# Will this change to a Trainium2 kernel pass its check?

The kernel runs 3 model parts in a row (nemotron, olmoe, olmo) on the 8 cores of one Trainium2 chip. It is written with Tile and Bass and kept as a source tree under src/, which a build step joins into one file. The check builds it, runs it in the instruction-level simulator with the race detector on, and compares the outputs with a reference. The source before the change passes.

## The change

~~~diff
--- a/src/common/rope.py
+++ b/src/common/rope.py
@@ -1,16 +1,16 @@
 from src.common.types import ALU
-def load_rows(nc, dst, cos, sin):
-    half = cos.shape[1]
+def load_rows(queue, dst, cos, sin):
     for i, src in enumerate((cos, sin)):
-        for j in range(2):
-            nc.scalar.dma_start(out=dst[:, i, j * half : (j + 1) * half], in_=src)
+        queue.dma_start(out=dst[:, i, :], in_=src)
 def tables(nc, arena, consts, cos_sin, cs, half):
     bank = arena.bank(name="tables")
     at = 0
     for rows in cs:
         t = rows.shape[0]
         for i in range(2):
-            nc.tensor.matmul(bank[0 : 2 * half, i * 256 + at : i * 256 + at + t], lhsT=rows[:, i, :], rhs=consts.ident[0:t, 0:t], start=True, stop=True)
+            for j in range(2):
+                out = bank[j * half : (j + 1) * half, i * 256 + at : i * 256 + at + t]
+                nc.tensor.matmul(out, lhsT=rows[:, i, :], rhs=consts.ident[0:t, 0:t], start=True, stop=True)
         at += t
     if 2 * half < 128:
         nc.vector.memset(cos_sin[:, 0, :], 1.0)
--- a/src/common/vectors.py
+++ b/src/common/vectors.py
@@ -1,10 +1,10 @@
 from src.common.transpose import to_columns
 from src.common.types import BF
-def load(kit, rows, vectors):
+def load(queue, rows, vectors):
     at = 0
     for v in vectors:
         n = v.shape[0] // 128
-        kit.nc.scalar.dma_start(out=rows[at : at + n, :], in_=v.rearrange("(j p) -> j p", p=128))
+        queue.dma_start(out=rows[at : at + n, :], in_=v.rearrange("(j p) -> j p", p=128))
         at += n
     return at
 def columns(kit, rows, count, gain, gain_b=None):
--- a/src/nemotron/plan.py
+++ b/src/nemotron/plan.py
@@ -14,8 +14,8 @@
         "n_rows": ((128,), BF, s, s),
         "n_gain": ((54,), F32, s, s + 3),
         "n_gain_b": ((54,), BF, s, s + 3),
-        "n_cs0": ((2, 64), BF, s, s),
-        "n_cs1": ((2, 64), BF, s, s),
+        "n_cs0": ((2, 32), BF, s, s),
+        "n_cs1": ((2, 32), BF, s, s),
         "n_cos_sin": ((2, T), BF, s, s + 2),
         "n_bn0": ((6, 6), F32, s, s),
         "n_bn1": ((6, 6), F32, s, s),
--- a/src/nemotron/start.py
+++ b/src/nemotron/start.py
@@ -5,7 +5,7 @@
 from src.nemotron.config import BLOCKS, HALF, T, TILES
 def gains(kit, st):
     rows = kit.arena.place("n_rows")
-    n = vectors.load(kit, rows, [kit.ins["nemotron_" + name] for name in ("g_a", "b_a", "g_m", "b_m")])
+    n = vectors.load(kit.nc.scalar, rows, [kit.ins["nemotron_" + name] for name in ("g_a", "b_a", "g_m", "b_m")])
     st.gain, st.gain_b = kit.arena.place("n_gain"), kit.arena.place("n_gain_b")
     vectors.columns(kit, rows, n, st.gain, st.gain_b)
 def load(kit, st):
@@ -14,10 +14,11 @@
     st.own = [kit.arena.place(f"n_own{i}") for i in range(2)]
     for i, (t0, n) in enumerate(TILES):
         nc.sync.dma_start(out=st.x[i][0:n, :], in_=x[t0 : t0 + n, :])
-        nc.scalar.dma_start(out=st.own[i][0:n, :], in_=x[t0 : t0 + n, bass.ds(kit.pid * 384, 384)])
+    for i, (t0, n) in enumerate(TILES):
+        nc.sync.dma_start(out=st.own[i][0:n, :], in_=x[t0 : t0 + n, bass.ds(kit.pid * 384, 384)])
     cs = [kit.arena.place(f"n_cs{i}") for i in range(2)]
     for i, (t0, n) in enumerate(TILES):
-        rope.load_rows(nc, cs[i][0:n], kit.ins["nemotron_cos"][t0 : t0 + n, :], kit.ins["nemotron_sin"][t0 : t0 + n, :])
+        rope.load_rows(nc.scalar, cs[i][0:n], kit.ins["nemotron_cos"][t0 : t0 + n, :], kit.ins["nemotron_sin"][t0 : t0 + n, :])
     st.cs = [cs[i][0:n] for i, (_, n) in enumerate(TILES)]
 def turn(kit, st):
     nc = kit.nc
--- a/src/olmo/plan.py
+++ b/src/olmo/plan.py
@@ -8,7 +8,7 @@
     return {"olmo_" + k: v for k, v in spec.items()}
 def tiles(s):
     return {
-        "o_rows": ((128,), BF, s - 12, s - 12),
+        "o_rows": ((128,), BF, s - 12, s - 10),
         "o_gain": ((10,), F32, s - 12, s + 5),
         "o_qkv": ((6, B), BF, s, s + 2),
         "o_qsq": ((4, B), BF, s, s + 1),
--- a/src/olmo/start.py
+++ b/src/olmo/start.py
@@ -1,16 +1,18 @@
 from src.common import vectors
 from src.common.types import ALU, BF
 from src.olmo.config import CHUNK, HALF, PAIRS
-def set_up(kit, st):
+def load(kit, st):
     nc, a, ins = kit.nc, kit.arena, kit.ins
-    rows = a.place("o_rows")
-    n = vectors.load(kit, rows, [ins["olmo_" + name] for name in ("g_qn", "g_kn", "g_a2", "g_m2")])
+    st.rows = a.place("o_rows")
+    n = vectors.load(nc.sync, st.rows, [ins["olmo_" + name] for name in ("g_qn", "g_kn", "g_a2", "g_m2")])
     for i, name in enumerate(("cos", "sin")):
         for j in range(2):
-            nc.scalar.dma_start(out=rows[n + i : n + i + 1, j * HALF : (j + 1) * HALF], in_=ins["olmo_" + name][:, :])
-    st.gain = a.place("o_gain")
-    vectors.columns(kit, rows, n + 2, st.gain)
-    nc.vector.tensor_scalar(st.gain[0:HALF, 9:10], st.gain[0:HALF, 9:10], -1.0, None, op0=ALU.mult)
+            nc.sync.dma_start(out=st.rows[n + i : n + i + 1, j * HALF : (j + 1) * HALF], in_=ins["olmo_" + name][:, :])
+    st.count = n + 2
+def set_up(kit, st):
+    st.gain = kit.arena.place("o_gain")
+    vectors.columns(kit, st.rows, st.count, st.gain)
+    kit.nc.vector.tensor_scalar(st.gain[0:HALF, 9:10], st.gain[0:HALF, 9:10], -1.0, None, op0=ALU.mult)
 def keys(kit, st):
     nc, a = kit.nc, kit.arena
     for i in range(PAIRS // CHUNK):
--- a/src/olmoe/plan.py
+++ b/src/olmoe/plan.py
@@ -8,12 +8,12 @@
     return {"olmoe_" + k: v for k, v in spec.items()}
 def tiles(s):
     return {
-        "e_rows": ((128,), BF, s - 6, s - 6),
+        "e_rows": ((128,), BF, s - 6, s - 4),
         "e_gain": ((22,), F32, s - 6, s + 3),
-        "e_cs": ((2, 128), BF, s - 6, s - 6),
+        "e_cs": ((2, 64), BF, s - 6, s - 4),
         "e_cos_sin": ((2, T), BF, s - 6, s + 2),
-        "e_gates": ((EXPERTS,), BF, s - 6, s - 6),
-        "e_diag": ((EXPERTS, T), BF, s - 6, s - 6),
+        "e_gates": ((EXPERTS,), BF, s - 6, s - 4),
+        "e_diag": ((EXPERTS, T), BF, s - 6, s - 4),
         "e_gate_rows": ((EXPERTS, T), F32, s - 6, s + 4),
         "e_xg": ((BLOCKS, T), BF, s, s + 1),
         "e_xsq": ((BLOCKS, T), BF, s, s),
--- a/src/olmoe/start.py
+++ b/src/olmoe/start.py
@@ -3,19 +3,19 @@
 from src.common.norms import rstd
 from src.common.types import ALU
 from src.olmoe.config import BLOCKS, D, EXPERTS, HALF, OWN, T
+def load(kit, st):
+    nc, a, ins = kit.nc, kit.arena, kit.ins
+    st.rows, st.cs, st.gates = a.place("e_rows"), a.place("e_cs"), a.place("e_gates")
+    st.count = vectors.load(nc.sync, st.rows, [ins["olmoe_" + name] for name in ("g_a", "g_qn", "g_kn", "g_m")])
+    rope.load_rows(nc.sync, st.cs[:], ins["olmoe_cos"][:, :], ins["olmoe_sin"][:, :])
+    nc.sync.dma_start(out=st.gates[:], in_=ins["olmoe_gates"][:, :])
 def set_up(kit, st):
-    nc, a, ins = kit.nc, kit.arena, kit.ins
-    rows = a.place("e_rows")
-    n = vectors.load(kit, rows, [ins["olmoe_" + name] for name in ("g_a", "g_qn", "g_kn", "g_m")])
-    st.gain = a.place("e_gain")
-    vectors.columns(kit, rows, n, st.gain)
-    cs, st.cos_sin = a.place("e_cs"), a.place("e_cos_sin")
-    rope.load_rows(nc, cs[:], ins["olmoe_cos"][:, :], ins["olmoe_sin"][:, :])
-    rope.tables(nc, a, kit.consts, st.cos_sin, [cs[:]], HALF)
-    gates, diag, st.gate_rows = a.place("e_gates"), a.place("e_diag"), a.place("e_gate_rows")
-    nc.scalar.dma_start(out=gates[:], in_=ins["olmoe_gates"][:, :])
+    nc, a = kit.nc, kit.arena
+    st.gain, st.cos_sin, st.gate_rows, diag = a.place("e_gain"), a.place("e_cos_sin"), a.place("e_gate_rows"), a.place("e_diag")
+    vectors.columns(kit, st.rows, st.count, st.gain)
+    rope.tables(nc, a, kit.consts, st.cos_sin, [st.cs[:]], HALF)
     for e in range(EXPERTS):
-        nc.gpsimd.tensor_scalar(diag[:, e, :], kit.consts.ident[:], gates[:, e : e + 1], None, op0=ALU.mult)
+        nc.gpsimd.tensor_scalar(diag[:, e, :], kit.consts.ident[:], st.gates[:, e : e + 1], None, op0=ALU.mult)
     bank = a.bank(name="gates")
     nc.tensor.matmul(bank[:], lhsT=kit.consts.ones[:], rhs=diag[:].rearrange("p e t -> p (e t)"), start=True, stop=True)
     nc.vector.tensor_copy(st.gate_rows[:].rearrange("p e t -> p (e t)"), bank[:])
--- a/src/schedule.py
+++ b/src/schedule.py
@@ -51,9 +51,11 @@
             stream.pump()
         n_start.run(kit, n)
         n_qkv.run(kit, n)
+        e_start.load(kit, e)
+        o_start.load(kit, o)
+        n_attend.run(kit, n)
         e_start.set_up(kit, e)
         o_start.set_up(kit, o)
-        n_attend.run(kit, n)
         n_out.run(kit, n)
         n_up.run(kit, n)
         n_down.run(kit, n)
~~~

## Review

The change moves loads onto other DMA queues, stretches plan lifetimes and reorders src/schedule.py. Which files make up the source tree, so that the placement, queue and wait code can be found?

~~~text
$ wc -l src/*
    1 src/NAME
  206 src/build.py
   32 src/common/arena.py
   36 src/common/consts.py
   17 src/common/exchange.py
   12 src/common/kit.py
    5 src/common/layernorm.py
   16 src/common/linear.py
    7 src/common/norms.py
   25 src/common/rope.py
   41 src/common/section.py
   12 src/common/softmax.py
   75 src/common/stream.py
    8 src/common/transpose.py
   13 src/common/types.py
   15 src/common/vectors.py
    3 src/common/weights.py
    8 src/main.py
   61 src/nemotron/attend.py
   12 src/nemotron/config.py
   18 src/nemotron/down.py
   24 src/nemotron/hand_over.py
   37 src/nemotron/out.py
   70 src/nemotron/plan.py
   20 src/nemotron/qkv.py
   58 src/nemotron/start.py
   35 src/nemotron/up.py
   11 src/olmo/config.py
   20 src/olmo/finish.py
   27 src/olmo/mix.py
   45 src/olmo/mlp.py
   25 src/olmo/out.py
   70 src/olmo/plan.py
   21 src/olmo/qkv.py
   44 src/olmo/scores.py
   32 src/olmo/start.py
   41 src/olmoe/attend.py
    9 src/olmoe/config.py
   50 src/olmoe/experts.py
   21 src/olmoe/hand_over.py
   22 src/olmoe/out.py
   63 src/olmoe/plan.py
   24 src/olmoe/qkv.py
   34 src/olmoe/start.py
   79 src/schedule.py
 1505 total
~~~

The listing shows a small tree with src/common/arena.py at 32 lines and three plan files. How does the arena turn a plan entry such as e_rows or o_rows into an SBUF address, and how does bank() pick a PSUM bank?

~~~text
$ cat -n src/common/arena.py | sed -n '1,32p'
1	from src.common.types import BF, F32, size_of
2	BANK = 2048
3	BANKS = 8
4	class Arena:
5	    def __init__(self, tc, pool, psum, tiles, fixed):
6	        self.tc, self.pool, self.psum, self.tiles = tc, pool, psum, tiles
7	        self.at, self.top = lay_out(tiles, fixed)
8	    def place(self, name, parts=128):
9	        free, dtype, _, _ = self.tiles[name]
10	        return self.pool.tile([parts, *free], dtype, name=name, tag=name, bufs=1, offset=self.at[name])
11	    def bank(self, dtype=F32, name="bank"):
12	        return self.psum.tile([128, BANK // size_of(dtype)], dtype, name=name, tag="bank")
13	def bytes_of(free, dtype):
14	    n = size_of(dtype)
15	    for f in free:
16	        n *= f
17	    return -(-n // 64) * 64
18	def lay_out(tiles, fixed):
19	    at, top, placed = {}, fixed, []
20	    order = sorted(tiles, key=lambda n: (-(tiles[n][3] - tiles[n][2]), -bytes_of(*tiles[n][:2])))
21	    for name in order:
22	        free, dtype, born, dies = tiles[name]
23	        size, spot = bytes_of(free, dtype), fixed
24	        rivals = sorted((at[o], at[o] + bytes_of(*tiles[o][:2])) for o in placed if tiles[o][2] <= dies and born <= tiles[o][3])
25	        for low, high in rivals:
26	            if spot + size <= low:
27	                break
28	            spot = max(spot, high)
29	        at[name] = spot
30	        placed.append(name)
31	        top = max(top, spot + size)
32	    return at, top
~~~

The same listing gives src/schedule.py 79 lines, and the change moves set_up behind n_attend there. In what order do the sections run, and what is the step value s passed to each plan?

~~~text
$ cat -n src/schedule.py | sed -n '1,79p'
1	from types import SimpleNamespace
2	from concourse.mybir import EngineType
3	from src.common import consts
4	from src.common.arena import Arena
5	from src.common.kit import Kit
6	from src.common.section import Sections
7	from src.common.stream import SLOT, Stream
8	from src.common.types import BF
9	from src.nemotron import attend as n_attend
10	from src.nemotron import down as n_down
11	from src.nemotron import hand_over as n_hand_over
12	from src.nemotron import out as n_out
13	from src.nemotron import plan as n_plan
14	from src.nemotron import qkv as n_qkv
15	from src.nemotron import start as n_start
16	from src.nemotron import up as n_up
17	from src.olmo import finish as o_finish
18	from src.olmo import mix as o_mix
19	from src.olmo import mlp as o_mlp
20	from src.olmo import out as o_out
21	from src.olmo import plan as o_plan
22	from src.olmo import qkv as o_qkv
23	from src.olmo import scores as o_scores
24	from src.olmo import start as o_start
25	from src.olmoe import attend as e_attend
26	from src.olmoe import experts as e_experts
27	from src.olmoe import hand_over as e_hand_over
28	from src.olmoe import out as e_out
29	from src.olmoe import plan as e_plan
30	from src.olmoe import qkv as e_qkv
31	from src.olmoe import start as e_start
32	SLOTS = 19
33	FIRST = {"nemotron": 0, "olmoe": 7, "olmo": 13}
34	def program(tc, ins, outs):
35	    nc = tc.nc
36	    plan = consts.tiles(0, 99) | n_plan.tiles(FIRST["nemotron"]) | e_plan.tiles(FIRST["olmoe"]) | o_plan.tiles(FIRST["olmo"])
37	    plan |= {"x_1": ((8, 576), BF, 6, 9), "x_2": ((8, 256), BF, 12, 17)}
38	    with (
39	        tc.tile_pool(name="arena", bufs=1) as pool,
40	        tc.psum_pool(name="psum", bufs=8) as psum,
41	        tc.manual_schedule(engines={EngineType.PE, EngineType.SP}),
42	    ):
43	        arena = Arena(tc, pool, psum, plan, SLOTS * SLOT * 2)
44	        stream = Stream(tc, pool, SLOTS)
45	        kit = Kit(tc, nc, ins, outs, arena, consts.Consts(nc, arena), stream, Sections(tc, stream), nc.partition_id())
46	        loads = n_plan.loads(ins) + e_plan.loads(ins)
47	        stream.plan(loads + o_plan.loads(ins), [name for name, _ in loads] + o_plan.freed())
48	        n, e, o = SimpleNamespace(), SimpleNamespace(), SimpleNamespace()
49	        n_start.load(kit, n)
50	        with kit.sections("fill"):
51	            stream.pump()
52	        n_start.run(kit, n)
53	        n_qkv.run(kit, n)
54	        e_start.set_up(kit, e)
55	        o_start.set_up(kit, o)
56	        n_attend.run(kit, n)
57	        n_out.run(kit, n)
58	        n_up.run(kit, n)
59	        n_down.run(kit, n)
60	        x_1 = arena.place("x_1")
61	        n_hand_over.run(kit, n, x_1[:])
62	        e_start.run(kit, e, x_1[:].rearrange("p r (m t) -> p (r m) t", m=3))
63	        n_hand_over.store(kit, x_1[:])
64	        e_qkv.run(kit, e)
65	        e_attend.run(kit, e)
66	        e_out.run(kit, e)
67	        e_experts.run(kit, e)
68	        o_start.keys(kit, o)
69	        x_2 = arena.place("x_2")
70	        e_hand_over.run(kit, e, x_2[:])
71	        e_hand_over.store(kit, x_2[:])
72	        x = x_2[:].rearrange("p r (m t) -> p (r m) t", m=2)[:, :, 0:48]
73	        o.x = x_2
74	        o_qkv.run(kit, o, x)
75	        o_scores.run(kit, o)
76	        o_mix.run(kit, o)
77	        o_out.run(kit, o)
78	        o_mlp.run(kit, o, x)
79	        o_finish.run(kit, o)
~~~

The arena gives each tile a planned byte offset by lifetime, bank() draws from a pool of 8, and PE and SP are under manual_schedule. Where does src/common/stream.py issue its weight loads, and on which engine do they wait for a slot?

~~~text
$ cat -n src/common/stream.py | sed -n '1,75p'
1	from collections import deque
2	from src.common.types import BF
3	SLOT = 4096
4	def count(free):
5	    n = 1
6	    for f in free:
7	        n *= f
8	    return n
9	class Entry:
10	    def __init__(self, name, parts):
11	        self.name, self.parts = name, parts
12	        assert sum(count(free) for _, free in parts) <= SLOT, name
13	        self.slot = self.after = self.freed = self.section = self.level = None
14	class Stream:
15	    def __init__(self, tc, pool, slots):
16	        self.tc, self.nc = tc, tc.nc
17	        self.tiles = [pool.tile([128, SLOT], BF, name=f"ring{i}", tag=f"ring{i}", bufs=1, offset=2 * SLOT * i) for i in range(slots)]
18	        self.sems = [tc.alloc_semaphore(f"loaded{i}") for i in range(slots)]
19	        self.section, self.order, self.entries, self.issued = None, [], {}, 0
20	    def plan(self, loads, freed):
21	        self.order = [Entry(name, parts) for name, parts in loads]
22	        self.entries = {e.name: e for e in self.order}
23	        assert sorted(freed) == sorted(self.entries)
24	        free, later = deque((s, None) for s in range(len(self.tiles))), deque(freed)
25	        for e in self.order:
26	            if not free:
27	                gone = self.entries[later.popleft()]
28	                assert gone.slot is not None, f"the ring is full at {e.name}, before {gone.name} is loaded"
29	                free.append((gone.slot, gone))
30	            e.slot, e.after = free.popleft()
31	    def open(self, section):
32	        self.section, self.raised, self.read = section, dict.fromkeys(range(len(self.tiles)), 0), {}
33	    def close(self, section):
34	        for s, n in self.raised.items():
35	            if n:
36	                section.done.setdefault((self.sems[s], n), []).append(self.tiles[s])
37	        for s, token in self.read.items():
38	            section.finished(token, self.tiles[s])
39	        self.section = None
40	    def pump(self):
41	        while self.issued < len(self.order):
42	            e = self.order[self.issued]
43	            if e.after is not None and e.after.freed is None:
44	                break
45	            if e.parts:
46	                self.issue(e)
47	            self.issued += 1
48	    def issue(self, e):
49	        if e.after is not None and e.after.section is self.section:
50	            self.section.wait("sp", e.after.freed)
51	        for (src, _), dst in zip(e.parts, self.views(e)):
52	            self.nc.sync.dma_start(out=dst, in_=src).then_inc(self.sems[e.slot], 16)
53	        self.raised[e.slot] += 16 * len(e.parts)
54	        e.section, e.level = self.section, self.raised[e.slot]
55	    def views(self, e):
56	        out, at = [], 0
57	        for _, free in e.parts:
58	            v = self.tiles[e.slot][:, at : at + count(free)]
59	            out.append(v.rearrange("p (a b) -> p a b", a=free[0]) if len(free) == 2 else v)
60	            at += count(free)
61	        return out
62	    def take(self, name):
63	        e = self.entries[name]
64	        assert e.level is not None, f"{name} is not issued before it is taken"
65	        if e.section is self.section:
66	            self.nc.tensor.wait_ge(self.sems[e.slot], e.level)
67	        return self.views(e)
68	    def kept(self, name):
69	        return self.tiles[self.entries[name].slot]
70	    def end(self, name, ins):
71	        e = self.entries[name]
72	        e.freed, e.section = self.section.mark("pe", ins), self.section
73	        self.read[e.slot] = e.freed
74	        self.pump()
75	        return e.freed
~~~

The change halves n_cs0 and n_cs1 and leaves other nemotron entries alone. Which tiles does src/nemotron/plan.py keep alive through steps 0 to 6, where the stretched entries must fit?

~~~text
$ cat -n src/nemotron/plan.py | sed -n '1,70p'
1	from src.common.types import ALL, BF, F32
2	from src.common.weights import rows
3	from src.nemotron.config import BLOCKS, FF, HEADS, OWN, T, WIDE
4	def shards():
5	    cols = (None, ALL)
6	    spec = {"w_q": cols, "w_k": cols, "w_v": cols, "w_o": cols, "w_up": cols, "w_down": (ALL, None), "g_m": (ALL,), "b_m": (ALL,)}
7	    return {"nemotron_" + k: v for k, v in spec.items()}
8	def tiles(s):
9	    return {
10	        "n_x0": ((3072,), BF, s, s + 1),
11	        "n_x1": ((3072,), BF, s, s + 1),
12	        "n_own0": ((384,), BF, s, s + 3),
13	        "n_own1": ((384,), BF, s, s + 3),
14	        "n_rows": ((128,), BF, s, s),
15	        "n_gain": ((54,), F32, s, s + 3),
16	        "n_gain_b": ((54,), BF, s, s + 3),
17	        "n_cs0": ((2, 64), BF, s, s),
18	        "n_cs1": ((2, 64), BF, s, s),
19	        "n_cos_sin": ((2, T), BF, s, s + 2),
20	        "n_bn0": ((6, 6), F32, s, s),
21	        "n_bn1": ((6, 6), F32, s, s),
22	        "n_mv": ((2, 2), F32, s, s),
23	        "n_diag": ((2, 2, 128), F32, s, s),
24	        "n_stat_a": ((2, T), F32, s, s + 1),
25	        "n_xg": ((BLOCKS, WIDE), BF, s, s + 1),
26	        "n_cols_a": ((5, 2), F32, s + 1, s + 1),
27	        "n_cols_m": ((FF, 2), F32, s + 4, s + 4),
28	        "n_t1": ((5, T), F32, s + 1, s + 2),
29	        "n_qkv": ((5, T), BF, s + 1, s + 2),
30	        "n_v": ((2, 128), BF, s + 2, s + 2),
31	        "n_rot": ((4, T), BF, s + 2, s + 2),
32	        "n_tmp": ((4, T), BF, s + 2, s + 2),
33	        "n_s0": ((HEADS, 128), F32, s + 2, s + 2),
34	        "n_s1": ((HEADS, T), F32, s + 2, s + 2),
35	        "n_small0": ((9,), F32, s + 2, s + 2),
36	        "n_small1": ((9,), F32, s + 2, s + 2),
37	        "n_p0": ((HEADS, 128), BF, s + 2, s + 2),
38	        "n_p1": ((HEADS, T), BF, s + 2, s + 2),
39	        "n_pt0": ((HEADS, T), BF, s + 2, s + 2),
40	        "n_pt1": ((HEADS, 64), BF, s + 2, s + 2),
41	        "n_mix": ((HEADS, T), BF, s + 2, s + 3),
42	        "n_mixes": ((8, HEADS, T), BF, s + 2, s + 3),
43	        "n_x_mid": ((OWN, T), F32, s + 3, s + 6),
44	        "n_sq": ((OWN, T), F32, s + 3, s + 4),
45	        "n_send": ((OWN, WIDE), BF, s + 3, s + 4),
46	        "n_sums": ((2, T), F32, s + 3, s + 4),
47	        "n_all": ((8, OWN, WIDE), BF, s + 3, s + 4),
48	        "n_all_sums": ((2, T), F32, s + 3, s + 4),
49	        "n_stat_m": ((3, T), F32, s + 4, s + 4),
50	        "n_u1": ((FF, T), F32, s + 4, s + 5),
51	        "n_hid": ((FF, T), BF, s + 4, s + 5),
52	        "n_part": ((BLOCKS, T), BF, s + 5, s + 6),
53	        "n_parts": ((8, OWN, T), BF, s + 5, s + 6),
54	        "n_y": ((OWN, T), BF, s + 6, s + 7),
55	        "n_out": ((3072,), BF, s + 6, s + 8),
56	        "n_out1": ((3072,), BF, s + 6, s + 8),
57	    }
58	def loads(ins):
59	    w = {k: ins["nemotron_w_" + k] for k in ("q", "k", "v", "o", "up", "down")}
60	    out = []
61	    for i in range(4):
62	        out.append((f"n_qkv{i}", [rows(w[x], 6 * i, 6) for x in "qkv"]))
63	    for i in range(3):
64	        out.append((f"n_o{i}", [rows(w["o"], 8 * i, 8)]))
65	    for third in range(3):
66	        for i in range(3):
67	            out.append((f"n_up{third}{i}", [rows(w["up"], 8 * i, 8, third * 384, third * 384 + 384)]))
68	    for core in range(8):
69	        out.append((f"n_down{core}", [rows(w["down"], 0, 9, core * 384, core * 384 + 384)]))
70	    return out
~~~

The change writes the rope rows once and runs two matmuls per row tile and table with output partitions starting at j times half. How does the rest of src/common/rope.py read the bank afterwards?

~~~text
$ cat -n src/common/rope.py | sed -n '1,25p'
1	from src.common.types import ALU
2	def load_rows(nc, dst, cos, sin):
3	    half = cos.shape[1]
4	    for i, src in enumerate((cos, sin)):
5	        for j in range(2):
6	            nc.scalar.dma_start(out=dst[:, i, j * half : (j + 1) * half], in_=src)
7	def tables(nc, arena, consts, cos_sin, cs, half):
8	    bank = arena.bank(name="tables")
9	    at = 0
10	    for rows in cs:
11	        t = rows.shape[0]
12	        for i in range(2):
13	            nc.tensor.matmul(bank[0 : 2 * half, i * 256 + at : i * 256 + at + t], lhsT=rows[:, i, :], rhs=consts.ident[0:t, 0:t], start=True, stop=True)
14	        at += t
15	    if 2 * half < 128:
16	        nc.vector.memset(cos_sin[:, 0, :], 1.0)
17	        nc.vector.memset(cos_sin[:, 1, :], 0.0)
18	    nc.vector.tensor_copy(cos_sin[0 : 2 * half, 0, :], bank[0 : 2 * half, 0:at])
19	    nc.vector.tensor_scalar(cos_sin[0:half, 1, :], bank[0:half, 256 : 256 + at], -1.0, None, op0=ALU.mult)
20	    nc.vector.tensor_copy(cos_sin[half : 2 * half, 1, :], bank[half : 2 * half, 256 : 256 + at])
21	def rotate(nc, out, q, swapped, cos, sin, tmp):
22	    shape = list(q.shape)
23	    nc.vector.tensor_tensor(tmp, swapped, sin.unsqueeze(1).broadcast_to(shape), op=ALU.mult)
24	    nc.vector.tensor_tensor(out, q, cos.unsqueeze(1).broadcast_to(shape), op=ALU.mult)
25	    nc.vector.tensor_tensor(out, out, tmp, op=ALU.add)
~~~

Plan sizes depend on named constants such as T, EXPERTS, BLOCKS, OWN and B in the config files. What values does src/nemotron/config.py give to T, BLOCKS and OWN?

~~~text
$ grep -rnE '^[A-Z_0-9, ]+ = |\(\(.*(BF|F32), born, dies|\(\(.*, (BF|F32), ' src
src/nemotron/config.py:1:NAME = "nemotron"
src/nemotron/config.py:2:T = 192
src/nemotron/config.py:3:TILES = ((0, 128), (128, 64))
src/nemotron/config.py:4:D = 3072
src/nemotron/config.py:5:BLOCKS = 24
src/nemotron/config.py:6:OWN = 3
src/nemotron/config.py:7:HEADS = 3
src/nemotron/config.py:8:HALF = 32
src/nemotron/config.py:9:FF = 9
src/nemotron/config.py:10:SCALE = 0.088388348
src/nemotron/config.py:11:WIDE = T + 2
src/nemotron/config.py:12:UP_PER = 2
src/nemotron/plan.py:10:        "n_x0": ((3072,), BF, s, s + 1),
src/nemotron/plan.py:11:        "n_x1": ((3072,), BF, s, s + 1),
src/nemotron/plan.py:12:        "n_own0": ((384,), BF, s, s + 3),
src/nemotron/plan.py:13:        "n_own1": ((384,), BF, s, s + 3),
src/nemotron/plan.py:14:        "n_rows": ((128,), BF, s, s),
src/nemotron/plan.py:15:        "n_gain": ((54,), F32, s, s + 3),
src/nemotron/plan.py:16:        "n_gain_b": ((54,), BF, s, s + 3),
src/nemotron/plan.py:17:        "n_cs0": ((2, 64), BF, s, s),
src/nemotron/plan.py:18:        "n_cs1": ((2, 64), BF, s, s),
src/nemotron/plan.py:19:        "n_cos_sin": ((2, T), BF, s, s + 2),
src/nemotron/plan.py:20:        "n_bn0": ((6, 6), F32, s, s),
src/nemotron/plan.py:21:        "n_bn1": ((6, 6), F32, s, s),
src/nemotron/plan.py:22:        "n_mv": ((2, 2), F32, s, s),
src/nemotron/plan.py:23:        "n_diag": ((2, 2, 128), F32, s, s),
src/nemotron/plan.py:24:        "n_stat_a": ((2, T), F32, s, s + 1),
src/nemotron/plan.py:25:        "n_xg": ((BLOCKS, WIDE), BF, s, s + 1),
src/nemotron/plan.py:26:        "n_cols_a": ((5, 2), F32, s + 1, s + 1),
src/nemotron/plan.py:27:        "n_cols_m": ((FF, 2), F32, s + 4, s + 4),
src/nemotron/plan.py:28:        "n_t1": ((5, T), F32, s + 1, s + 2),
src/nemotron/plan.py:29:        "n_qkv": ((5, T), BF, s + 1, s + 2),
src/nemotron/plan.py:30:        "n_v": ((2, 128), BF, s + 2, s + 2),
src/nemotron/plan.py:31:        "n_rot": ((4, T), BF, s + 2, s + 2),
src/nemotron/plan.py:32:        "n_tmp": ((4, T), BF, s + 2, s + 2),
src/nemotron/plan.py:33:        "n_s0": ((HEADS, 128), F32, s + 2, s + 2),
src/nemotron/plan.py:34:        "n_s1": ((HEADS, T), F32, s + 2, s + 2),
src/nemotron/plan.py:35:        "n_small0": ((9,), F32, s + 2, s + 2),
src/nemotron/plan.py:36:        "n_small1": ((9,), F32, s + 2, s + 2),
src/nemotron/plan.py:37:        "n_p0": ((HEADS, 128), BF, s + 2, s + 2),
(198 lines in all)
~~~

The schedule places the constants for steps 0 to 99 at the base of the arena. What are the constants in src/common/consts.py, and which engine writes ident, which the new matmuls read?

~~~text
$ cat -n src/common/consts.py | sed -n '1,36p'
1	from concourse.masks import make_causal_mask, make_identity
2	from src.common.types import BF, F32, MASKED
3	def tiles(first, last):
4	    return {
5	        "ident_f": ((128,), F32, first, last),
6	        "ident": ((128,), BF, first, last),
7	        "ones_f": ((128,), F32, first, last),
8	        "ones": ((128,), BF, first, last),
9	        "causal": ((128,), F32, first, last),
10	        "causal_tail": ((192,), F32, first, last),
11	        "eps": ((2,), F32, first, last),
12	        "swap_64": ((128,), BF, first, last),
13	        "swap_32": ((128,), BF, first, last),
14	    }
15	class Consts:
16	    def __init__(self, nc, arena):
17	        self.ident_f, self.ident = arena.place("ident_f"), arena.place("ident")
18	        self.ones_f, self.ones = arena.place("ones_f"), arena.place("ones")
19	        self.causal, self.causal_tail = arena.place("causal"), arena.place("causal_tail")
20	        self.swap_64, self.swap_32 = arena.place("swap_64"), arena.place("swap_32")
21	        eps = arena.place("eps")
22	        nc.vector.memset(eps[:, 0:1], 1e-05)
23	        nc.vector.memset(eps[:, 1:2], 1e-06)
24	        self.eps_5, self.eps_6 = eps[:, 0:1], eps[:, 1:2]
25	        make_identity(nc, self.ident_f[:])
26	        nc.vector.tensor_copy(self.ident[:], self.ident_f[:])
27	        nc.vector.memset(self.ones_f[:], 1.0)
28	        nc.vector.memset(self.ones[:], 1.0)
29	        make_causal_mask(nc, self.causal[:], mask_val=MASKED)
30	        nc.gpsimd.memset(self.causal_tail[:, 0:128], 0.0)
31	        nc.gpsimd.tensor_copy(self.causal_tail[0:64, 128:192], self.causal[0:64, 0:64])
32	        for swap, n in ((self.swap_64, 64), (self.swap_32, 32)):
33	            nc.vector.tensor_copy(swap[:, 0:n], self.ident[:, n : 2 * n])
34	            nc.vector.tensor_copy(swap[:, n : 2 * n], self.ident[:, 0:n])
35	            if 2 * n < 128:
36	                nc.vector.tensor_copy(swap[:, 2 * n :], self.ident[:, 2 * n :])
~~~

Which docs lines state how manual_schedule, offset tiles and done= order waits?

~~~text
$ grep -rnE 'tc\.manual_schedule|done=\{|`done=|offset=N' docs
(library or docs, not printed)
~~~

The grep pointed to 02-tile.md lines 135 to 194: does manual order still get data waits?

~~~text
$ cat -n docs/trainium-docs/programming-models/02-tile.md | sed -n '132,206p'
(library or docs, not printed)
~~~

The grep also pointed to 02-tile.md line 48, which covers tiles at hand-set offsets. What does it require of the writes and reads of overlapping tiles?

~~~text
$ cat -n docs/trainium-docs/programming-models/02-tile.md | sed -n '24,64p'
(library or docs, not printed)
~~~

The new loads store st.rows, st.cs, st.gates and st.count in the shared namespaces, and set_up turns the rows to columns through vectors.columns. Does another line reassign or use these names, and what are T and HALF for olmoe?

~~~text
$ grep -rnE 'st\.(rows|cs|gates|count)\b|^(T|HALF|EXPERTS|OWN|B|D|PAIRS|CHUNK)\b.*=|partition_id|to_columns' src
src/nemotron/config.py:2:T = 192
src/nemotron/config.py:4:D = 3072
src/nemotron/config.py:6:OWN = 3
src/nemotron/config.py:8:HALF = 32
src/nemotron/start.py:21:    st.cs = [cs[i][0:n] for i, (_, n) in enumerate(TILES)]
src/nemotron/start.py:58:    rope.tables(nc=kit.nc, arena=kit.arena, consts=kit.consts, cos_sin=st.cos_sin, cs=st.cs, half=HALF)
src/schedule.py:45:        kit = Kit(tc, nc, ins, outs, arena, consts.Consts(nc, arena), stream, Sections(tc, stream), nc.partition_id())
src/common/transpose.py:1:def to_columns(nc, out, rows, ident):
src/common/vectors.py:1:from src.common.transpose import to_columns
src/common/vectors.py:12:    to_columns(kit.nc, bank[:, 0:count], rows[0:count, :], kit.consts.ident)
src/olmoe/config.py:1:T = 128
src/olmoe/config.py:2:D = 2048
src/olmoe/config.py:4:OWN = 2
src/olmoe/config.py:6:EXPERTS = 4
src/olmoe/config.py:8:HALF = 64
src/olmo/config.py:1:B = 48
src/olmo/config.py:2:D = 2048
src/olmo/config.py:4:OWN = 2
src/olmo/config.py:6:PAIRS = HEADS * B
src/olmo/config.py:8:CHUNK = 16
src/olmo/config.py:10:HALF = 64
~~~

st.rows, st.cs, st.gates and st.count reach no src/ line outside the changed functions except nemotron's own st.cs; T is 128 and HALF 64 for olmoe. 02-tile.md says manual order still gets data waits, and the first write to an offset tile is held back until any tile written before it on the same bytes is used for the last time. Does the changed kernel pass its check?

## Verdict

1. The change moves loads from scalar to SP, splits olmo and olmoe start into load and set_up around n_attend, stretches lives to step 3, and doubles rope rows by two matmuls.
2. Memory: arena.py 18-32 worked out by hand, in bytes above fixed. e_diag lands at 8064-9088, n_cos_sin at 9088-9856, e_rows, e_cs, o_rows and e_gates at 9856-10688, n_xg at 10688-20032, n_mix at 10688-11840 (n_xg dies at 1). n_cs0 and n_cs1 take 8064-8320, dead after step 0, before e_diag. Live tiles do not overlap. The highest end, n_hid at 48384-51840, is the same with the old plan, so overflow is closed.
3. SP order: manual_schedule fixes it. The new loads stand after n_qkv's refills, on bytes with no step 0 tenant, so they wait for no later work.
4. PE order: set_up follows n_attend and waits for loads already issued. n_out follows. The order is closed for PE and SP.
5. Semaphores: stream.py 52 increments slot semaphores; plain loads do not. Tile adds data waits.
6. Matmul: outputs start at partition 0 and at 32 (nemotron) or 64 (olmoe), lhsT at row 0. Both halves copied in rope.py 18-20 are written.
7. Whether kit.pid works on SP is open; it likely works on all engines. That risk weighs most, and it likely comes out well.

Forecast: passes.

## The check

~~~text
tile_stack_nemotron_olmoe_olmo.py: 43 modules, 1348 lines
Relative error of output 0 in the simulator: 4.843e-03
Relative error of output 1 in the simulator: 5.624e-03
Relative error of output 2 in the simulator: 7.382e-03
1 passed
~~~

## What the pass rests on

The changed kernel passed with relative errors of 4.843e-03, 5.624e-03 and 7.382e-03. With the duplicate row loads gone, src/common/rope.py rests on the loop that runs two matmuls per row tile and table to fill both halves of the bank. Does the check notice when the second half is not written?

The loop over j in tables replaces the duplicated columns that load_rows used to write. It guards the copies from bank[half : 2 * half], which read partitions that no other line of tables writes. With one pass, partitions from 32 to 63 for nemotron and from 64 to 127 for olmoe keep whatever an earlier bank left there or nothing at all, so the vector copies into cos_sin should read PSUM bytes not last written through this tile, and the read check should stop the run.

~~~diff
--- a/src/common/rope.py
+++ b/src/common/rope.py
@@ -8,7 +8,7 @@
     for rows in cs:
         t = rows.shape[0]
         for i in range(2):
-            for j in range(2):
+            for j in range(1):
                 out = bank[j * half : (j + 1) * half, i * 256 + at : i * 256 + at + t]
                 nc.tensor.matmul(out, lhsT=rows[:, i, :], rhs=consts.ident[0:t, 0:t], start=True, stop=True)
         at += t
~~~

Bad read: the simulator likely stops at the vector copy from the tables bank in src/common/rope.py for nemotron, with an uninitialized or potentially conflicting read of partitions 32 to 63.

~~~text
tile_stack_nemotron_olmoe_olmo.py: 43 modules, 1348 lines
E   concourse.bass_interp.WorkerFailure: Worker process crashed during simulation: 1 (exit code 1), 2 (exit code 1), 3 (exit code 1), 4 (exit code 1), 5 (exit code 1), 6 (exit code 1), 7 (exit code 1), 8 (exit code 1)
E   Worker 1 raised RuntimeError: Attempt to read data for psum tensor tables_346 (id: 8) accessed memory that's partially uninitialized [len(self.mem_ids) = 134]
E   caused by RuntimeError: in instruction I-353: OpDebugInfo(OpDebugInfoData { op_name: None, tensorizer_id: None, filename: Some("tile_stack_nemotron_olmoe_olmo.py"), lineno: Some(280), bass_funcname: Some("common_rope__tables"), kernel_name: Some("test_tile_stack_nemotron_olmoe_olmo:timed_kernel"), 
E   (The other workers' errors are in this exception's `raised`, and on stderr.)
1 failed
~~~

## Why

In src/common/rope.py, load_rows now writes the cosine and sine rows once, and for each row tile and table the loop over j in tables runs one matmul into the lower half of the bank rows and one into the upper half, so the copies into cos_sin read written PSUM bytes. The changed kernel passed; with range(2) cut to range(1), worker 1 raised a partially uninitialized read of tables_346 in common_rope__tables. That run bears out the two-half write alone: no run isolates the loads moved to nc.sync, the plan lives stretched to step 3, or set_up moved behind n_attend in src/schedule.py. The table copies held where matmuls had written both halves that they read, from doubled rows before the change and in two passes after it, and failed where the second pass was gone.

Read before the verdict: src/common/arena.py:1-32, src/schedule.py:1-79, src/common/stream.py:1-75, src/nemotron/plan.py:1-70, src/common/rope.py:1-25, src/common/consts.py:1-36, docs/trainium-docs/programming-models/02-tile.md:132-206, docs/trainium-docs/programming-models/02-tile.md:24-64.
